# Will this change to a Trainium2 kernel pass its check?

The kernel runs 3 model parts in a row (mamba780, stable3, mt5d) on the 8 cores of one Trainium2 chip. It is written with Tile and Bass and kept as a source tree under src/, which a build step joins into one file. The check builds it, runs it in the instruction-level simulator with the race detector on, and compares the outputs with a reference. The source before the change passes.

## The change

~~~diff
--- a/src/main.py
+++ b/src/main.py
@@ -23,9 +23,5 @@
         for loads in (mamba_plan.small_loads, stable_plan.small_loads):
             for name, pieces in loads(k):
                 k.stream.start(name, pieces, "scalar")
-        consts.make(k)
-        consts.make_late(k)
-        schedule.mamba(k)
-        schedule.stable(k)
-        schedule.mt5(k)
+        schedule.run(k)
 
--- a/src/mamba780/inproj.py
+++ b/src/mamba780/inproj.py
@@ -1,23 +1,28 @@
 from src.common import pe
 from src.common.base import F32, FN, P
-from src.mamba780.config import CC, HEADS, KC, PIECE, T, UC
+from src.mamba780.config import CC, HEADS, KC, PIECE, PIECES, T, UC
 def steps(k):
     ps = k.bank(6, (P, HEADS), F32, "m_ps_dt")
     pe.chain(k, ps[:], [(k["m_ht"][:, c, :], k["m_wdt"][:, c, :]) for c in range(KC)])
     return ps
-def project(k, ps, name, chunks):
-    for c in range(KC):
-        for m in range(chunks):
-            opens = c == 0 and m % 4 == 0
-            weight = k[f"{name}{c // PIECE}"][:, c % PIECE, m * P : (m + 1) * P]
-            k.nc.tensor.matmul(ps[:, m, :], weight, k["m_ht"][:, c, :], start=opens, stop=c == KC - 1, skip_group_check=True)
+class Projection:
+    def __init__(self, k, name, bank, chunks):
+        self.k, self.name, self.chunks = k, name, chunks
+        self.ps = k.bank(bank, (P, chunks, T), F32, "ps_" + name)
+    def add(self, n):
+        k, weight = self.k, self.k[f"{self.name}{n}"]
+        for c in range(PIECE):
+            for m in range(self.chunks):
+                opens = n == 0 and c == 0 and m % 4 == 0
+                closes = n == PIECES - 1 and c == PIECE - 1
+                k.nc.tensor.matmul(self.ps[:, m, :], weight[:, c, m * P : (m + 1) * P], k["m_ht"][:, n * PIECE + c, :], start=opens, stop=closes, skip_group_check=True)
 def channels(k):
-    ps = k.bank(0, (P, UC, T), F32, "m_ps_u")
-    project(k, ps, "m_wu", UC)
-    k.nc.scalar.copy(k["m_ut"][:, :2, 3 : 3 + T], ps[:, :2, :])
-    k.nc.vector.tensor_copy(k["m_ut"][:, 2:, 3 : 3 + T], ps[:, 2:, :])
+    return Projection(k, "m_wu", 0, UC)
 def gate(k):
-    ps = k.bank(2, (P, CC, T), F32, "m_ps_z")
-    project(k, ps, "m_wz", CC)
-    k.nc.scalar.activation(out=k["m_gate"][:], in_=ps[:], func=FN.Silu)
+    return Projection(k, "m_wz", 2, CC)
+def keep_channels(k, u):
+    k.nc.scalar.copy(k["m_ut"][:, 4:, 3 : 3 + T], u.ps[:, 4:, :])
+    k.nc.vector.tensor_copy(k["m_ut"][:, :4, 3 : 3 + T], u.ps[:, :4, :])
+def keep_gate(k, z):
+    k.nc.scalar.activation(out=k["m_gate"][:], in_=z.ps[:], func=FN.Silu)
 
--- a/src/mamba780/norm.py
+++ b/src/mamba780/norm.py
@@ -1,25 +1,27 @@
 from src.common import pe
-from src.common.base import ALU, BF16, F32, FN, P, spread
+from src.common.base import ALU, BF16, F32, P, spread
 from src.common.norms import rms_scale
-from src.mamba780.config import CC, CH, D, EPS, HEADS, KC, T, TAPS, UC
-def vectors(k):
-    nc = k.nc
+from src.mamba780.config import CC, EPS, HEADS, KC, T, TAPS, UC
+def spread_vectors(k):
     ps = k.bank(3, (P, 3 * HEADS), F32, "m_ps_vec")
     pe.chain(k, ps[:], [(k["ones"][:1, :], k["m_small"][:])])
-    nc.vector.tensor_copy(k["m_vec"][:], ps[:])
+    k.nc.vector.tensor_copy(k["m_vec"][:], ps[:])
+def diagonals(k):
+    nc = k.nc
     for half in range(2):
         rows = slice(64 * half, 64 * half + 64)
-        nc.vector.tensor_copy(k["m_scol"][rows, :], k["m_vec"][rows, 2 * HEADS + half :: 2])
-    col = k.bank(7, (P, 2, 512), BF16, "m_ps_col")
+        nc.gpsimd.tensor_copy(k["m_scol"][rows, :], k["m_vec"][rows, 2 * HEADS + half :: 2])
+    col = k.bank(7, (P, UC, TAPS), BF16, "m_ps_tap")
     for m in range(UC):
-        pe.flip(k, col[:, 0, TAPS * m : TAPS * m + TAPS], k["m_taps"][:, m * P : (m + 1) * P])
-    pe.flip(k, col[:, 1, :CC], k["m_go"][:])
-    nc.vector.tensor_copy(k["m_tcol"][:], col[:, 0, : UC * TAPS].rearrange("p (m j) -> p m j", j=TAPS))
-    nc.vector.tensor_copy(k["m_gcol"][:], col[:, 1, :CC])
+        pe.flip(k, col[:, m, :], k["m_taps"][:, m * P : (m + 1) * P])
+    nc.vector.tensor_copy(k["m_tcol"][:], col[:])
     for m in range(UC):
         nc.gpsimd.tensor_tensor(out=k["m_diag"][:, m], in0=spread(k["ident"][:], 1, TAPS), in1=spread(k["m_tcol"][:, m], 2, P), op=ALU.mult)
     nc.gpsimd.tensor_tensor(out=k["m_sdiag"][:], in0=spread(k["ident"][:], 1, CC), in1=spread(k["m_scol"][:], 2, P), op=ALU.mult)
-    nc.gpsimd.memset(k["m_ut"][:, :, :3], 0.0)
+def gain_columns(k):
+    col = k.bank(7, (P, CC), BF16, "m_ps_go")
+    pe.flip(k, col[:], k["m_go"][:])
+    k.nc.vector.tensor_copy(k["m_gcol"][:], col[:])
 def norm(k):
     nc = k.nc
     rms_scale(k, k["m_scale"][:], k["m_x"][:], k["m_junk"][:], EPS)
--- a/src/mamba780/outproj.py
+++ b/src/mamba780/outproj.py
@@ -33,7 +33,7 @@
         nc.vector.bn_stats(out=stat[:, 6 * n : 6 * n + 6], in_=out[:, a:b])
 def hand_over(k, every):
     exchange.gather(k, every[:].bitcast(F32), k["m_out"][FIRST:].bitcast(F32))
-    pe.warm(k, 4, k["m_mg"][:].rearrange("p c t -> p (c t)"), WARM)
+    pe.warm(k, 4, k["m_out"][:, :OUT], 2 * WARM)
 def store(k, every):
     first, out = k["m_first"], k.outs[0].rearrange("p (r n) -> p r n", r=8)
     k.nc.gpsimd.dma_start(out=out[FIRST:], in_=every[:, :, :OUT])
--- a/src/mamba780/plan.py
+++ b/src/mamba780/plan.py
@@ -6,21 +6,21 @@
     ("m_xs", (P, OUT), BF16, "boot", "mamba_out"),
     ("m_small", (1, 3 * HEADS), BF16, "boot", "mamba_in"),
     ("m_ga", (P, KC), BF16, "boot", "mamba_norm"),
-    ("m_go", (CC, P), BF16, "boot", "mamba_in"),
-    ("m_taps", (TAPS, UC * P), BF16, "boot", "mamba_in"),
+    ("m_go", (CC, P), BF16, "boot", "mamba_mix"),
+    ("m_taps", (TAPS, UC * P), BF16, "boot", "mamba_decay"),
     ("m_wdt", (P, KC, HEADS), BF16, "boot", "mamba_in"),
-    *((f"m_wu{n}", (P, PIECE, UC * P), BF16, "boot", "mamba_in") for n in range(PIECES)),
-    *((f"m_wz{n}", (P, PIECE, CH), BF16, "boot", "mamba_in") for n in range(PIECES)),
+    *((f"m_wu{n}", (P, PIECE, UC * P), BF16, "boot", "mamba_decay") for n in range(PIECES)),
+    *((f"m_wz{n}", (P, PIECE, CH), BF16, "boot", "mamba_mix") for n in range(PIECES)),
     ("m_wo", (P, CC, D), BF16, "boot", "mamba_out"),
     ("m_junk", (P, D), BF16, "mamba_norm", "mamba_norm"),
     ("m_xn", (P, D), BF16, "mamba_norm", "mamba_norm"),
     ("m_scale", (P, 1), F32, "mamba_norm", "mamba_norm"),
-    ("m_ht", (P, KC, T), BF16, "mamba_norm", "mamba_in"),
+    ("m_ht", (P, KC, T), BF16, "mamba_norm", "mamba_mix"),
     ("m_vec", (P, 3 * HEADS), F32, "mamba_norm", "mamba_decay"),
     ("m_gcol", (P, CC), F32, "mamba_norm", "mamba_mix"),
-    ("m_tcol", (P, UC, TAPS), BF16, "mamba_norm", "mamba_in"),
+    ("m_tcol", (P, UC, TAPS), BF16, "mamba_norm", "mamba_decay"),
     ("m_diag", (P, UC, TAPS, P), BF16, "mamba_norm", "mamba_conv"),
-    ("m_scol", (P, CC), F32, "mamba_norm", "mamba_in"),
+    ("m_scol", (P, CC), F32, "mamba_norm", "mamba_decay"),
     ("m_sdiag", (P, CC, P), BF16, "mamba_norm", "mamba_mix"),
     ("m_ut", (P, UC, T + 4), BF16, "boot", "mamba_conv"),
     ("m_gate", (P, CC, T), F32, "mamba_in", "mamba_mix"),
@@ -52,10 +52,11 @@
     yield "m_ga", one(i["mamba780_g_a"][:].rearrange("(p c) -> p c", p=P))
     yield "m_wdt", one(i["mamba780_w_dt"][:, :].rearrange("(p c) n -> p c n", p=P))
     yield "m_wz0", one(wz[:, parts[0], :])
+    taps = i["mamba780_taps"]
     for n, part in enumerate(parts):
         yield f"m_wu{n}", [(at[:, :, :CH], wu[:, part, ds(pid * CH, CH)]), (at[:, :, CH:], wu[:, part, 8 * CH :])]
-    taps = i["mamba780_taps"]
-    yield "m_taps", [(at[:, :CH], taps[:, ds(pid * CH, CH)]), (at[:, CH:], taps[:, 8 * CH :])]
+        if n == 0:
+            yield "m_taps", [(at[:, :CH], taps[:, ds(pid * CH, CH)]), (at[:, CH:], taps[:, 8 * CH :])]
     for n, part in enumerate(parts[1:]):
         yield f"m_wz{n + 1}", one(wz[:, part, :])
     yield "m_go", one(i["mamba780_g_o"][:].rearrange("(c p) -> c p", p=P))
--- a/src/schedule.py
+++ b/src/schedule.py
@@ -1,5 +1,5 @@
-from src.common import pe
-from src.common.base import F32, P
+from src.common import consts, pe
+from src.common.base import ENGINE, F32, P
 from src.mamba780 import conv, decay, inproj
 from src.mamba780 import mix as mamba_mix
 from src.mamba780 import norm as mamba_norm
@@ -15,23 +15,32 @@
     "mt5_self", "mt5_cross", "mt5_ffn", "end",
 ]
 def mamba(k):
-    pe.warm(k, 7, k["ones"][:], 36)
+    pe.warm(k, 7, k["ones"][:], 20)
     swap = mamba_out.open_exchange(k)
     k.enter("mamba_norm")
     mamba_norm.norm(k)
     k.enter("mamba_in")
-    dt = inproj.steps(k)
-    mamba_norm.vectors(k)
+    mamba_norm.spread_vectors(k)
+    steps = inproj.steps(k)
+    u, z = inproj.channels(k), inproj.gate(k)
+    z.add(0)
     k.enter("mamba_decay")
-    decay.step_sizes(k, dt)
+    decay.step_sizes(k, steps)
+    u.add(0)
+    mamba_norm.diagonals(k)
     decay.fades(k)
-    inproj.channels(k)
-    inproj.gate(k)
+    u.add(1)
+    u.add(2)
+    inproj.keep_channels(k, u)
     k.enter("mamba_conv")
+    z.add(1)
     conv.conv(k)
     k.enter("mamba_mix")
     mamba_mix.links(k)
     mamba_mix.values(k)
+    z.add(2)
+    inproj.keep_gate(k, z)
+    mamba_norm.gain_columns(k)
     mamba_mix.mix(k)
     k.enter("mamba_out")
     mamba_out.shares(k, swap)
@@ -47,17 +56,28 @@
     k.enter("stable_pairs")
     qkv.query(k)
     values.clear_pad(k)
+    k.enter("stable_t0")
+    first = [scores.products(k, 0, a) for a in range(2)]
+    scores.sums(k, 0, 0, first[0])
+    qkv.key_and_value(k)
+    scores.sums(k, 0, 1, first[1])
+    scores.softmax(k, 0)
     mix = k.bank(7, (P, HEADS * B), F32, "s_ps_mix")
-    for t in range(TILES):
-        k.enter(f"stable_t{t}")
+    for t in range(1, TILES + 1):
+        if t < TILES:
+            k.enter(f"stable_t{t}")
+            first = [scores.products(k, t, 0)]
+        values.weights(k, t - 1)
+        if t < TILES:
+            first.append(scores.products(k, t, 1))
+            for a in range(2):
+                scores.sums(k, t, a, first[a])
+        values.turn(k, t - 1)
+        if t < TILES:
+            scores.softmax(k, t)
+        values.mix(k, t - 1, mix)
         if t == 1:
             mamba_out.store(k, k["s_y0"])
-        s = scores.scores(k, t)
-        if t == 0:
-            qkv.key_and_value(k)
-        scores.softmax(k, t, s)
-        values.weights(k, t)
-        values.mix(k, t, mix)
     values.finish(k, mix)
     k.enter("stable_out")
     stable_out.send(k)
@@ -73,4 +93,11 @@
     cross.run(k)
     k.enter("mt5_ffn")
     ffn.run(k)
+def run(k):
+    with k.tc.manual_schedule(engines={ENGINE.PE, ENGINE.Activation, ENGINE.DVE, ENGINE.Pool}):
+        consts.make(k)
+        consts.make_late(k)
+        mamba(k)
+        stable(k)
+        mt5(k)
 
--- a/src/stable3/norm.py
+++ b/src/stable3/norm.py
@@ -42,7 +42,7 @@
             else:
                 nc.vector.tensor_scalar(out=out, in0=in_, scalar1=gain, scalar2=bias, op0=ALU.mult, op1=ALU.add)
 def plain_row(k):
-    nc, x = k.nc, k["s_x2"]
-    nc.gpsimd.tensor_copy(x[:, :WIDE].rearrange("p (r n) -> p r n", n=OUT), k["s_y0"][:, :, :OUT])
-    nc.gpsimd.tensor_copy(x[:, WIDE:], x[:, : D - WIDE])
+    act, x = k.nc.scalar, k["s_x2"]
+    act.copy(x[:, :WIDE].rearrange("p (r n) -> p r n", n=OUT), k["s_y0"][:, :, :OUT])
+    act.copy(x[:, WIDE:], x[:, : D - WIDE])
 
--- a/src/stable3/plan.py
+++ b/src/stable3/plan.py
@@ -7,9 +7,9 @@
     ("s_g", (2 * KC, P), BF16, "boot", "stable_norm"),
     ("s_turn", (1, 2 * TURN), BF16, "boot", "stable_norm"),
     ("s_wq", (P, KC, CH), BF16, "boot", "stable_pairs"),
-    ("s_wk", (P, KC, CH), BF16, "mamba_hand", "stable_t0"),
+    ("s_wk", (P, KC, CH), BF16, "stable_norm", "stable_t0"),
     ("s_wv", (P, KC, CH), BF16, "stable_norm", "stable_t0"),
-    *((f"s_k{t}{a}", (P, HALF, E), BF16, "stable_norm", f"stable_t{t}") for t in range(TILES) for a in range(2)),
+    *((f"s_k{t}{a}", (P, HALF, E), BF16, ("boot", "mamba_hand")[a] if t == 0 else "stable_norm", f"stable_t{t}") for t in range(TILES) for a in range(2)),
     *((f"s_v{t}{a}", (P, FILLED), BF16, "stable_norm" if t < 2 else "stable_t1", f"stable_t{t}") for t in range(TILES) for a in range(2)),
     ("s_wo", (E, 32, CH), BF16, "stable_t1", "stable_out"),
     ("s_gb", (P, 2, KC), F32, "mamba_norm", "stable_norm"),
@@ -37,13 +37,15 @@
 ]
 def loads(k):
     i = k.ins
-    for n in "qkv":
-        yield f"s_w{n}", [(at[:], i[f"stable3_w_{n}"][:, :].rearrange("(c p) n -> p c n", p=P))]
     past = i["stable3_k_past"].rearrange("b h s e -> (b h) s e").rearrange("(t p) s e -> t p s e", p=P)
     keys = [(f"s_k{t}{a}", [(at[:], past[t, :, a * HALF : (a + 1) * HALF, :])]) for t in range(TILES) for a in range(2)]
+    new = [(f"s_w{n}", [(at[:], i[f"stable3_w_{n}"][:, :].rearrange("(c p) n -> p c n", p=P))]) for n in "qkv"]
     past = i["stable3_v_past"].rearrange("b h (p i) e -> (b h p) (i e)", i=GROUP).rearrange("(o p) n -> p o n", p=P)
     values = [(f"s_v{n // 2}{n % 2}", [(at[:], past[:, n * BLOCK : (n + 1) * BLOCK, :])]) for n in range(2 * TILES)]
-    yield from keys[:4]
+    yield new[0]
+    yield from keys[:2]
+    yield from new[1:]
+    yield from keys[2:4]
     yield from values[:2]
     yield from keys[4:]
     yield from values[2:]
--- a/src/stable3/qkv.py
+++ b/src/stable3/qkv.py
@@ -2,7 +2,7 @@
 from src.common.base import ALU, AX, F32, P, spread
 from src.stable3.config import B, CH, E, HEADS, KC, TILES, TURN
 def project(k, n):
-    ps = k.bank(n + 1, (B, CH), F32, "s_ps_qkv")
+    ps = k.bank((1, 6, 7)[n], (B, CH), F32, "s_ps_qkv")
     pe.chain(k, ps[:], [(k["s_ht"][:, c, :], k["s_w" + "qkv"[n]][:, c, :]) for c in range(KC)])
     k.nc.scalar.copy(k["s_qkv"][:, n, :], ps[:])
 def pairs(k, first, count):
--- a/src/stable3/scores.py
+++ b/src/stable3/scores.py
@@ -1,24 +1,22 @@
 from src.common import pe
 from src.common.base import ALU, AX, F32, FN, P, spread
 from src.stable3.config import E, HALF, RUN, SCALE
-def scores(k, t):
-    nc = k.nc
-    q = spread(k["s_q"][:, t, :], 1, HALF)
-    for a in range(2):
-        prod = k[f"s_prod{a}"]
-        nc.vector.tensor_tensor(out=prod[:], in0=k[f"s_k{t}{a}"][:], in1=q, op=ALU.mult)
-        ps = k.bank(2 * a, (P, 2, 512), F32, "s_ps_s")
-        part = HALF // 2
-        for g in range(2):
-            rows = prod[:, g * part : (g + 1) * part]
-            out = ps[:, g, : part * RUN].rearrange("p (s e) -> p s e", e=RUN)
-            pe.chain(k, out, [(k["ident"][:], rows[:, :, e : e + RUN]) for e in range(0, E, RUN)])
-        sums = k["s_s"][:, t, a * HALF : (a + 1) * HALF].rearrange("p (g s) -> p g s", g=2)
-        nc.vector.tensor_reduce(out=sums, in_=ps[:, :, : part * RUN].rearrange("p g (s e) -> p g s e", e=RUN), axis=AX.X, op=ALU.add)
-    return k["s_s"][:, t, :]
-def softmax(k, t, s):
+def products(k, t, a):
+    prod, part = k[f"s_prod{a}"], HALF // 2
+    k.nc.vector.tensor_tensor(out=prod[:], in0=k[f"s_k{t}{a}"][:], in1=spread(k["s_q"][:, t, :], 1, HALF), op=ALU.mult)
+    ps = k.bank(2 * a, (P, 2, 512), F32, "s_ps_s")
+    for g in range(2):
+        rows = prod[:, g * part : (g + 1) * part]
+        out = ps[:, g, : part * RUN].rearrange("p (s e) -> p s e", e=RUN)
+        pe.chain(k, out, [(k["ident"][:], rows[:, :, e : e + RUN]) for e in range(0, E, RUN)])
+    return ps
+def sums(k, t, a, ps):
+    part = HALF // 2
+    out = k["s_s"][:, t, a * HALF : (a + 1) * HALF].rearrange("p (g s) -> p g s", g=2)
+    k.nc.vector.tensor_reduce(out=out, in_=ps[:, :, : part * RUN].rearrange("p g (s e) -> p g s e", e=RUN), axis=AX.X, op=ALU.add)
+def softmax(k, t):
     nc, soft = k.nc, k["s_soft"][:, t]
-    new = k["s_new"][:, t : t + 1]
+    s, new = k["s_s"][:, t, :], k["s_new"][:, t : t + 1]
     top, shift, total, fresh = (soft[:, n : n + 1] for n in range(4))
     nc.vector.tensor_reduce(out=top, in_=s, axis=AX.X, op=ALU.max)
     nc.vector.tensor_scalar(out=shift, in0=top, scalar1=new, scalar2=-SCALE, op0=ALU.max, op1=ALU.mult)
--- a/src/stable3/values.py
+++ b/src/stable3/values.py
@@ -3,18 +3,17 @@
 from src.stable3.config import BLOCK, E, FILLED, GROUP, HEADS, S
 def weights(k, t):
     nc, soft = k.nc, k["s_soft"][:, t]
-    inverse = soft[:, 4:5]
-    pm = k[f"s_pm{t % 2}"]
-    p = k["s_p"][:, t, :].rearrange("m (p i) -> m i p", i=GROUP)
+    inverse, p = soft[:, 4:5], k["s_p"][:, t, :]
+    nc.vector.tensor_scalar(out=p, in0=p, scalar1=inverse, scalar2=None, op0=ALU.mult)
+    out = k[f"s_pm{t % 2}"][:].rearrange("m i (g p) -> m i g p", g=GROUP)
     mask = spread(spread(k["octet"][:], 1, GROUP), 3, S // GROUP)
-    out = pm[:].rearrange("m i (g p) -> m i g p", g=GROUP)
-    nc.vector.tensor_scalar(out=k["s_p"][:, t, :], in0=k["s_p"][:, t, :], scalar1=inverse, scalar2=None, op0=ALU.mult)
-    nc.vector.tensor_tensor(out=out, in0=spread(p, 2, GROUP), in1=mask, op=ALU.mult)
+    nc.vector.tensor_tensor(out=out, in0=spread(p.rearrange("m (p i) -> m i p", i=GROUP), 2, GROUP), in1=mask, op=ALU.mult)
+    nc.vector.tensor_scalar(out=k["s_vs"][:, t, :E], in0=k["s_vn"][:, t, :], scalar1=soft[:, 3:4], scalar2=inverse, op0=ALU.mult, op1=ALU.mult)
+def turn(k, t):
     ps = k.bank(4 + t % 2, (P, GROUP, P), BF16, "s_ps_pt")
     for i in range(GROUP):
-        pe.flip(k, ps[:, i, :], pm[:, i, :])
-    nc.scalar.copy(k[f"s_pt{t % 2}"][:], ps[:])
-    nc.vector.tensor_scalar(out=k["s_vs"][:, t, :E], in0=k["s_vn"][:, t, :], scalar1=soft[:, 3:4], scalar2=inverse, op0=ALU.mult, op1=ALU.mult)
+        pe.flip(k, ps[:, i, :], k[f"s_pm{t % 2}"][:, i, :])
+    k.nc.scalar.copy(k[f"s_pt{t % 2}"][:], ps[:])
 def mix(k, t, ps):
     pe.chain(k, ps[:, t * P : (t + 1) * P], [(k["s_vs"][:, t, :], k["ident"][:])], first=t == 0, last=False)
     pt = k[f"s_pt{t % 2}"]
~~~

## Review

The old schedule runs weights and mix of step t inside stage stable_t{t}; the changed one runs them after entering stable_t{t+1}, save for the last step, after which no further stable_t stage is entered. Which tiles of src/stable3/plan.py end at stable_t{t}, and which open at stable_t1 and stable_t2?

~~~text
$ cat -n src/stable3/plan.py | sed -n '1,54p'
1	from src.common.base import BF16, F32, P, at
2	from src.mamba780.config import SLOT
3	from src.stable3.config import B, BLOCK, CH, D, E, FILLED, GROUP, HALF, HEADS, KC, S, TILES, TURN, WIDE
4	ROWS = [
5	    ("s_y0", (B, 8, SLOT), BF16, "mamba_hand", "stable_t1"),
6	    ("s_x2", (B, D), BF16, "stable_norm", "stable_out"),
7	    ("s_g", (2 * KC, P), BF16, "boot", "stable_norm"),
8	    ("s_turn", (1, 2 * TURN), BF16, "boot", "stable_norm"),
9	    ("s_wq", (P, KC, CH), BF16, "boot", "stable_pairs"),
10	    ("s_wk", (P, KC, CH), BF16, "mamba_hand", "stable_t0"),
11	    ("s_wv", (P, KC, CH), BF16, "stable_norm", "stable_t0"),
12	    *((f"s_k{t}{a}", (P, HALF, E), BF16, "stable_norm", f"stable_t{t}") for t in range(TILES) for a in range(2)),
13	    *((f"s_v{t}{a}", (P, FILLED), BF16, "stable_norm" if t < 2 else "stable_t1", f"stable_t{t}") for t in range(TILES) for a in range(2)),
14	    ("s_wo", (E, 32, CH), BF16, "stable_t1", "stable_out"),
15	    ("s_gb", (P, 2, KC), F32, "mamba_norm", "stable_norm"),
16	    ("s_cs", (P, 2, 2 * TURN), F32, "mamba_norm", "stable_t0"),
17	    ("s_stat", (B, 27, 6), F32, "mamba_hand", "stable_norm"),
18	    ("s_mean", (B, 4), F32, "mamba_hand", "stable_norm"),
19	    ("s_xn", (B, WIDE), BF16, "mamba_hand", "stable_norm"),
20	    ("s_ht", (P, KC, B), BF16, "mamba_hand", "stable_t0"),
21	    ("s_qkv", (B, 3, CH), BF16, "stable_pairs", "stable_t0"),
22	    ("s_rot", (P, 2, TILES, 2 * TURN), F32, "stable_pairs", "stable_t0"),
23	    ("s_q", (P, TILES, E), BF16, "stable_pairs", "stable_t2"),
24	    ("s_kn", (P, TILES, E), F32, "stable_t0", "stable_t0"),
25	    ("s_vn", (P, TILES, E), F32, "stable_t0", "stable_t2"),
26	    ("s_new", (P, TILES), F32, "stable_t0", "stable_t2"),
27	    *((f"s_prod{a}", (P, HALF, E), BF16, "stable_pairs", "stable_t2") for a in range(2)),
28	    ("s_s", (P, TILES, S), F32, "stable_t0", "stable_t2"),
29	    ("s_soft", (P, TILES, 8), F32, "stable_t0", "stable_t2"),
30	    ("s_p", (P, TILES, S), BF16, "stable_t0", "stable_t2"),
31	    *((f"s_{n}{a}", (P, GROUP, P), BF16, "stable_t0", "stable_t2") for n in ("pm", "pt") for a in range(2)),
32	    ("s_vs", (P, TILES, P), BF16, "stable_t0", "stable_t2"),
33	    ("s_mix", (E, HEADS, B), BF16, "stable_t2", "stable_out"),
34	    ("s_all", (E, 8, HEADS * B), BF16, "stable_t1", "stable_out"),
35	    ("s_out", (B, CH), BF16, "stable_out", "stable_out"),
36	    ("s_every", (B, 8, CH), BF16, "stable_out", "mt5_self"),
37	]
38	def loads(k):
39	    i = k.ins
40	    for n in "qkv":
41	        yield f"s_w{n}", [(at[:], i[f"stable3_w_{n}"][:, :].rearrange("(c p) n -> p c n", p=P))]
42	    past = i["stable3_k_past"].rearrange("b h s e -> (b h) s e").rearrange("(t p) s e -> t p s e", p=P)
43	    keys = [(f"s_k{t}{a}", [(at[:], past[t, :, a * HALF : (a + 1) * HALF, :])]) for t in range(TILES) for a in range(2)]
44	    past = i["stable3_v_past"].rearrange("b h (p i) e -> (b h p) (i e)", i=GROUP).rearrange("(o p) n -> p o n", p=P)
45	    values = [(f"s_v{n // 2}{n % 2}", [(at[:], past[:, n * BLOCK : (n + 1) * BLOCK, :])]) for n in range(2 * TILES)]
46	    yield from keys[:4]
47	    yield from values[:2]
48	    yield from keys[4:]
49	    yield from values[2:]
50	    yield "s_wo", [(at[:], i["stable3_w_o"][:, :].rearrange("(h e) n -> e h n", e=E))]
51	def small_loads(k):
52	    i = k.ins
53	    yield "s_g", [(at[n * KC : (n + 1) * KC], i[f"stable3_{name}_a"][:].rearrange("(c p) -> c p", p=P)) for n, name in enumerate("gb")]
54	    yield "s_turn", [(at[:, :TURN], i["stable3_cos"][:, :]), (at[:, TURN:], i["stable3_sin"][:, :])]
~~~

The plan shows s_v00 and s_v01 ending at stable_t0, while s_v20 and s_wo open at stable_t1. What are the mamba780 constants (T, HEADS, CC, UC, KC, PIECE, SLOT)?

~~~text
$ cat -n src/mamba780/config.py | sed -n '1,24p'
1	from src.common.base import ALL
2	T, D, INNER, STATE = 128, 1536, 3072, 128
3	KC = D // 128
4	PIECES = 3
5	PIECE = KC // PIECES
6	HEADS, E = 6, 64
7	CH = HEADS * E
8	CC = CH // 128
9	UC = CC + 2
10	TAPS = 4
11	OUT = D // 8
12	EPS = 1e-5
13	PARTS = ((0, 64), (64, 192))
14	SLOT = OUT + 24
15	PACK = OUT + 2
16	SHARDS = {
17	    "mamba780_w_z": (None, ALL),
18	    "mamba780_w_dt": (None, ALL),
19	    "mamba780_dt_bias": (ALL,),
20	    "mamba780_a_log": (ALL,),
21	    "mamba780_skip": (ALL,),
22	    "mamba780_g_o": (ALL,),
23	    "mamba780_w_o": (ALL, None),
24	}
~~~

The mamba780 constants decide the bank spans of the two projections. Which bank numbers and pe.warm targets appear over the whole of src/, so that the long-lived z and u projections can be compared with them?

~~~text
$ grep -rnE 'bank\(|pe\.warm|\.bank|def (warm|flip|chain)|psum' src
src/stable3/norm.py:8:    g = k.bank(6, (P, 2 * KC), BF16, "s_ps_g")
src/stable3/norm.py:11:    ps = k.bank(6, (P, 2 * TURN), F32, "s_ps_turn")
src/stable3/norm.py:34:        ps = k.bank(bank, (P, b - a, B), BF16, "s_ps_ht")
src/stable3/values.py:13:    ps = k.bank(4 + t % 2, (P, GROUP, P), BF16, "s_ps_pt")
src/stable3/outproj.py:8:    ps = k.bank(0, (B, CH), F32, "s_ps_out")
src/stable3/scores.py:10:        ps = k.bank(2 * a, (P, 2, 512), F32, "s_ps_s")
src/stable3/qkv.py:5:    ps = k.bank(n + 1, (B, CH), F32, "s_ps_qkv")
src/stable3/qkv.py:9:    ps = k.bank(4, (P, TILES, 512), F32, "s_ps_pair")
src/mamba780/mix.py:5:    ps = k.bank(7, (P, T), F32, "m_ps_link")
src/mamba780/mix.py:9:    ps = k.bank(3, (P, CC, P), BF16, "m_ps_val")
src/mamba780/mix.py:17:    ps = k.bank(6, (P, CC, T), F32, "m_ps_mix")
src/mamba780/mix.py:26:    ss = k.bank(7, (P, 1), F32, "m_ps_ss")
src/mamba780/norm.py:7:    ps = k.bank(3, (P, 3 * HEADS), F32, "m_ps_vec")
src/mamba780/norm.py:13:    col = k.bank(7, (P, 2, 512), BF16, "m_ps_col")
src/mamba780/norm.py:29:        ps = k.bank(4 + half, (P, KC // 2, T), BF16, "m_ps_ht")
src/mamba780/inproj.py:5:    ps = k.bank(6, (P, HEADS), F32, "m_ps_dt")
src/mamba780/inproj.py:15:    ps = k.bank(0, (P, UC, T), F32, "m_ps_u")
src/mamba780/inproj.py:20:    ps = k.bank(2, (P, CC, T), F32, "m_ps_z")
src/mamba780/decay.py:17:    run = k.bank(6, (P, HEADS), F32, "m_ps_run")
src/mamba780/decay.py:20:    ps = k.bank(4, (P, HEADS, T), F32, "m_ps_fade")
src/mamba780/conv.py:5:    ps = k.bank(0, (P, UC, T), F32, "m_ps_conv")
src/mamba780/outproj.py:15:        ps = k.bank(n, (T, PAIR), F32, "m_ps_share")
src/mamba780/outproj.py:22:    pe.warm(k, 4, k["m_mg"][:].rearrange("p c t -> p (c t)"), WARM)
src/mamba780/outproj.py:27:    ps = k.bank(0, (T, OUT), F32, "m_ps_out")
src/mamba780/outproj.py:36:    pe.warm(k, 4, k["m_mg"][:].rearrange("p c t -> p (c t)"), WARM)
src/schedule.py:18:    pe.warm(k, 7, k["ones"][:], 36)
src/schedule.py:50:    mix = k.bank(7, (P, HEADS * B), F32, "s_ps_mix")
src/common/arena.py:40:        self.psum = stack.enter_context(self.tc.psum_pool(name="banks", bufs=1))
src/common/arena.py:46:    def bank(self, first, shape, dtype, name):
src/common/arena.py:49:        return self.psum.tile(list(shape), dtype, name=f"{name}_{n}", offset=first * BANK)
src/common/pe.py:2:def chain(k, out, pairs, first=True, last=True):
src/common/pe.py:6:def warm(k, bank, view, n):
src/common/pe.py:7:    ps = k.bank(bank, (P, view.shape[-1]), F32, "warm")
src/common/pe.py:10:def flip(k, out, in_):
src/common/kernel.py:9:    def bank(self, *args):
src/common/kernel.py:10:        return self.arena.bank(*args)
src/mt5d/selfattn.py:14:    v = k.bank(2, (T, CH), F32, "t_ps_v")
src/mt5d/selfattn.py:17:    s = k.bank(3, (T, HEADS, T), F32, "t_ps_s")
src/mt5d/selfattn.py:21:    pt = k.bank(4, (T, HEADS, T), BF16, "t_ps_pt")
src/mt5d/selfattn.py:22:    mix = k.bank(5, (P, 2, T), F32, "t_ps_mix")
(51 lines in all)
~~~

With T 128, CC 3 and UC 5, the z sums fill bank 2 alone and the u sums banks 0 and 1; none of the other mamba780 banks printed before keep_gate lies on bank 2. The change drops the m_ut memset in norm.py. Does a complete list of memset and m_ut lines over src/ show any writer of m_ut columns 0 to 2 besides norm.py line 22?

~~~text
$ grep -rnE 'm_ut|memset|memzero' src
src/stable3/values.py:28:    k.nc.gpsimd.memset(k["s_vs"][:, :, E:], 0.0)
src/mamba780/norm.py:22:    nc.gpsimd.memset(k["m_ut"][:, :, :3], 0.0)
src/mamba780/inproj.py:17:    k.nc.scalar.copy(k["m_ut"][:, :2, 3 : 3 + T], ps[:, :2, :])
src/mamba780/inproj.py:18:    k.nc.vector.tensor_copy(k["m_ut"][:, 2:, 3 : 3 + T], ps[:, 2:, :])
src/mamba780/plan.py:25:    ("m_ut", (P, UC, T + 4), BF16, "boot", "mamba_conv"),
src/mamba780/conv.py:7:        pe.chain(k, ps[:, m, :], [(k["m_diag"][:, m, j, :], k["m_ut"][:, m, j : j + T]) for j in range(TAPS)])
src/common/consts.py:14:    k.nc.gpsimd.memset(out, keep)
src/common/consts.py:18:    k.nc.gpsimd.memset(k["ones"][:], 1.0)
src/common/consts.py:20:        k.nc.gpsimd.memset(k["eps"][:, n : n + 1], value)
src/mt5d/memory.py:6:    k.nc.gpsimd.memset(k["t_mix"][:], 0.0)
~~~

The complete m_ut list is to be judged with what a missing write means. How does lib/concourse report reads of memory that nothing wrote: is it a build refusal, a simulator error or poisoned data?

~~~text
$ grep -rnE '[Uu]ninit|unwritten|never written|not been written|before (it )?(was|is|being) written|read before' lib/concourse
(library or docs, not printed)
~~~

How does docs/ describe a pool tile whose offset overlaps an earlier one, and its release?

~~~text
$ grep -rnE 'manual_schedule|overlap|released|uninit|unwritten|poison' docs
(library or docs, not printed)
~~~

The complete list shows norm.py line 22 as the one writer of m_ut columns 0 to 2, and bass_interp_rust.pyi lines 453 to 465 point to a simulator check, on by default, for unwritten or foreign bytes. docs/trainium-docs/programming-models/02-tile.md line 48 speaks of overlapping offsets: what does it say of a displaced tile?

~~~text
$ cat -n docs/trainium-docs/programming-models/02-tile.md | sed -n '46,68p'
(library or docs, not printed)
~~~

Does src/mamba780/conv.py feed the three leading columns of m_ut to the tensor engine in every tap chain, with no writer of its own?

~~~text
$ cat -n src/mamba780/conv.py | sed -n '1,9p'
1	from src.common import pe
2	from src.common.base import F32, FN, P
3	from src.mamba780.config import T, TAPS, UC
4	def conv(k):
5	    ps = k.bank(0, (P, UC, T), F32, "m_ps_conv")
6	    for m in range(UC):
7	        pe.chain(k, ps[:, m, :], [(k["m_diag"][:, m, j, :], k["m_ut"][:, m, j : j + T]) for j in range(TAPS)])
8	    k.nc.scalar.activation(out=k["m_us"][:, 3:, :], in_=ps[:, 3:, :], func=FN.Silu)
9	    k.nc.scalar.activation(out=k["m_us"][:, :3, :], in_=ps[:, :3, :], func=FN.Silu)
~~~

conv.py settles the reader side of m_ut. The page's line 48 still needs weighing against the placement of s_v00. Which tiles does src/stable3/values.py read in mix, so that the reads of s_v00 after entering stable_t1 are certain?

~~~text
$ cat -n src/stable3/values.py | sed -n '1,30p'
1	from src.common import pe
2	from src.common.base import ALU, BF16, F32, P, spread
3	from src.stable3.config import BLOCK, E, FILLED, GROUP, HEADS, S
4	def weights(k, t):
5	    nc, soft = k.nc, k["s_soft"][:, t]
6	    inverse = soft[:, 4:5]
7	    pm = k[f"s_pm{t % 2}"]
8	    p = k["s_p"][:, t, :].rearrange("m (p i) -> m i p", i=GROUP)
9	    mask = spread(spread(k["octet"][:], 1, GROUP), 3, S // GROUP)
10	    out = pm[:].rearrange("m i (g p) -> m i g p", g=GROUP)
11	    nc.vector.tensor_scalar(out=k["s_p"][:, t, :], in0=k["s_p"][:, t, :], scalar1=inverse, scalar2=None, op0=ALU.mult)
12	    nc.vector.tensor_tensor(out=out, in0=spread(p, 2, GROUP), in1=mask, op=ALU.mult)
13	    ps = k.bank(4 + t % 2, (P, GROUP, P), BF16, "s_ps_pt")
14	    for i in range(GROUP):
15	        pe.flip(k, ps[:, i, :], pm[:, i, :])
16	    nc.scalar.copy(k[f"s_pt{t % 2}"][:], ps[:])
17	    nc.vector.tensor_scalar(out=k["s_vs"][:, t, :E], in0=k["s_vn"][:, t, :], scalar1=soft[:, 3:4], scalar2=inverse, op0=ALU.mult, op1=ALU.mult)
18	def mix(k, t, ps):
19	    pe.chain(k, ps[:, t * P : (t + 1) * P], [(k["s_vs"][:, t, :], k["ident"][:])], first=t == 0, last=False)
20	    pt = k[f"s_pt{t % 2}"]
21	    for o in range(2 * BLOCK):
22	        v, first, at = k[f"s_v{t}{o // BLOCK}"], o * GROUP, o % BLOCK * GROUP * E
23	        for i in range(GROUP):
24	            a = at + i * E
25	            w = min(P, FILLED - a)
26	            pe.chain(k, ps[:w, t * P + first : t * P + first + GROUP], [(v[:, a : a + w], pt[:, i, first : first + GROUP])], first=False)
27	def clear_pad(k):
28	    k.nc.gpsimd.memset(k["s_vs"][:, :, E:], 0.0)
29	def finish(k, ps):
30	    k.nc.vector.tensor_copy(k["s_mix"][:], ps[:E].rearrange("e (b h) -> e h b", h=HEADS))
~~~

values.py line 26 reads s_v00 in mix, and the page says an overlapping tile's first write waits for the last use of the earlier tile, which keeps s_v00 intact. bass_interp_rust.pyi lines 453 to 465 hold the simulator's check: what exactly does it raise on, and is it on by default?

~~~text
$ cat -n lib/concourse/bass_interp_rust.pyi | sed -n '448,470p'
(library or docs, not printed)
~~~

The stub's comment decides how a read of m_ut columns 0 to 2 ends. In src/stable3/qkv.py, does the pairs bank 4 to 6 open after the projections on banks 6 and 7 were copied, so that no cycle stops the build first?

~~~text
$ cat -n src/stable3/qkv.py | sed -n '1,35p'
1	from src.common import pe
2	from src.common.base import ALU, AX, F32, P, spread
3	from src.stable3.config import B, CH, E, HEADS, KC, TILES, TURN
4	def project(k, n):
5	    ps = k.bank(n + 1, (B, CH), F32, "s_ps_qkv")
6	    pe.chain(k, ps[:], [(k["s_ht"][:, c, :], k["s_w" + "qkv"[n]][:, c, :]) for c in range(KC)])
7	    k.nc.scalar.copy(k["s_qkv"][:, n, :], ps[:])
8	def pairs(k, first, count):
9	    ps = k.bank(4, (P, TILES, 512), F32, "s_ps_pair")
10	    row = ps[:, :, : count * E].rearrange("p t (n e) -> p t n e", e=E)
11	    for t in range(TILES):
12	        pe.chain(k, row[:, t], [(k["pick"][:, t, h, :], k["s_qkv"][:, first : first + count, h * E : (h + 1) * E]) for h in range(HEADS)])
13	    return row
14	def rotate(k, row, out):
15	    nc, rot, cs = k.nc, k["s_rot"], k["s_cs"]
16	    lo, hi, turn = slice(0, TURN), slice(TURN, 2 * TURN), slice(0, 2 * TURN)
17	    def table(n, part):
18	        return spread(cs[:, n, part], 1, TILES)
19	    nc.scalar.copy(out[:, :, 2 * TURN :], row[:, :, 2 * TURN :])
20	    nc.vector.tensor_tensor(out=rot[:, 0], in0=row[:, :, turn], in1=table(0, turn), op=ALU.mult)
21	    nc.vector.tensor_tensor(out=rot[:, 1, :, lo], in0=row[:, :, hi], in1=table(1, lo), op=ALU.mult)
22	    nc.vector.tensor_tensor(out=rot[:, 1, :, hi], in0=row[:, :, lo], in1=table(1, hi), op=ALU.mult)
23	    nc.vector.tensor_tensor(out=out[:, :, turn], in0=rot[:, 0], in1=rot[:, 1], op=ALU.add)
24	def query(k):
25	    project(k, 0)
26	    rotate(k, pairs(k, 0, 1)[:, :, 0], k["s_q"])
27	def key_and_value(k):
28	    nc = k.nc
29	    project(k, 1)
30	    project(k, 2)
31	    row = pairs(k, 1, 2)
32	    rotate(k, row[:, :, 0], k["s_kn"])
33	    nc.scalar.copy(k["s_vn"][:], row[:, :, 1])
34	    nc.vector.tensor_tensor(out=k["s_kn"][:], in0=k["s_kn"][:], in1=k["s_q"][:], op=ALU.mult)
35	    nc.vector.tensor_reduce(out=k["s_new"][:], in_=k["s_kn"][:], axis=AX.X, op=ALU.add)
~~~

The bank order in qkv.py bears on a deadlock before the simulator. conv.py line 7 against the removed norm.py line 22 is settled. Does the check stop at the unwritten m_ut columns, or does a cycle stop the build first?

## Verdict

1. The change fixes four engines' order, splits the projections, delays values.mix by one step, moves loads and drops norm.py line 22, the memset of m_ut[:, :, :3].
2. m_ut: the complete m_ut and memset list shows that line as the one writer of columns 0 to 2. keep_channels writes columns 3 to 130. conv.py line 7 still reads j to j+127 for j = 0 to 3, so the matmuls for j = 0, 1, 2 read them. The stub's lines 461 to 463 say that such reads raise by default. This likely fires.
3. Mamba banks: z is on 2, u on 0 and 1. Before keep_gate the others are 3, 4 to 5, 6 and 7; conv takes 0 to 1 after keep_channels. Closed.
4. Stable banks: the key and value projections use 6 and 7; pairs (4 to 6) follows their copies, and mix opens bank 7 afterwards. Closed.
5. s_v00 ends at stable_t1's entry in the plan, yet mix(0) reads it later (values.py line 22). 02-tile.md line 48 makes the first write of a tile on those bytes wait for the last use. Likely closed.
6. No cycle was found. The missing memset weighs most: likely a bad read at conv.

Forecast: bad read.

## The check

~~~text
tile_stack_mamba780_stable3_mt5d.py: 34 modules, 1066 lines
E   concourse.bass_interp.WorkerFailure: Worker process crashed during simulation: 1 (exit code 1), 2 (exit code 1), 3 (exit code 1), 4 (exit code 1), 5 (exit code 1), 6 (exit code 1), 7 (exit code 1), 8 (exit code 1)
E   Worker 1 raised RuntimeError: Attempt to read data for sbuf tensor m_ut_426 (id: 46) accessed memory that's partially uninitialized [len(self.mem_ids) = 150]
E   caused by RuntimeError: in instruction I-442: OpDebugInfo(OpDebugInfoData { op_name: None, tensorizer_id: None, filename: Some("tile_stack_mamba780_stable3_mt5d.py"), lineno: Some(192), bass_funcname: Some("common_pe__chain"), kernel_name: Some("test_tile_stack_mamba780_stable3_mt5d:timed_kernel"), 
E   (The other workers' errors are in this exception's `raised`, and on stderr.)
1 failed
~~~

## Finding the cause

The run answered the question: the build passed and the simulator stopped on a partially uninitialized read of m_ut in common_pe__chain, as the dropped memset implies. In the changed src/mamba780/norm.py, where on Pool can the clearing of columns 0 to 2 stand ahead of the m_diag products?

~~~text
$ cat -n src/mamba780/norm.py | sed -n '1,36p'
1	from src.common import pe
2	from src.common.base import ALU, BF16, F32, P, spread
3	from src.common.norms import rms_scale
4	from src.mamba780.config import CC, EPS, HEADS, KC, T, TAPS, UC
5	def spread_vectors(k):
6	    ps = k.bank(3, (P, 3 * HEADS), F32, "m_ps_vec")
7	    pe.chain(k, ps[:], [(k["ones"][:1, :], k["m_small"][:])])
8	    k.nc.vector.tensor_copy(k["m_vec"][:], ps[:])
9	def diagonals(k):
10	    nc = k.nc
11	    for half in range(2):
12	        rows = slice(64 * half, 64 * half + 64)
13	        nc.gpsimd.tensor_copy(k["m_scol"][rows, :], k["m_vec"][rows, 2 * HEADS + half :: 2])
14	    col = k.bank(7, (P, UC, TAPS), BF16, "m_ps_tap")
15	    for m in range(UC):
16	        pe.flip(k, col[:, m, :], k["m_taps"][:, m * P : (m + 1) * P])
17	    nc.vector.tensor_copy(k["m_tcol"][:], col[:])
18	    for m in range(UC):
19	        nc.gpsimd.tensor_tensor(out=k["m_diag"][:, m], in0=spread(k["ident"][:], 1, TAPS), in1=spread(k["m_tcol"][:, m], 2, P), op=ALU.mult)
20	    nc.gpsimd.tensor_tensor(out=k["m_sdiag"][:], in0=spread(k["ident"][:], 1, CC), in1=spread(k["m_scol"][:], 2, P), op=ALU.mult)
21	def gain_columns(k):
22	    col = k.bank(7, (P, CC), BF16, "m_ps_go")
23	    pe.flip(k, col[:], k["m_go"][:])
24	    k.nc.vector.tensor_copy(k["m_gcol"][:], col[:])
25	def norm(k):
26	    nc = k.nc
27	    rms_scale(k, k["m_scale"][:], k["m_x"][:], k["m_junk"][:], EPS)
28	    nc.vector.tensor_scalar(out=k["m_xn"][:], in0=k["m_x"][:], scalar1=k["m_scale"][:], scalar2=None, op0=ALU.mult)
29	    xn = k["m_xn"][:].rearrange("t (p c) -> t c p", c=KC)
30	    for half in range(2):
31	        ps = k.bank(4 + half, (P, KC // 2, T), BF16, "m_ps_ht")
32	        a = half * KC // 2
33	        for c in range(KC // 2):
34	            pe.flip(k, ps[:, c, :], xn[:, a + c, :])
35	        g = k["m_ga"][:, a : a + KC // 2]
36	        nc.vector.tensor_tensor(out=k["m_ht"][:, a : a + KC // 2, :], in0=ps[:], in1=spread(g, 2, T), op=ALU.mult)
~~~

The changed norm.py lines 9 to 20 answer where: right after line 10, before the Pool copies that need m_vec and the products that need m_tcol. The memset reads no other tile. Does the kernel pass once these columns are cleared again, or does a second fault stand behind the stopped read?

The message names tensor m_ut as partially uninitialized, read by an instruction from common_pe__chain. conv.py line 7 feeds pe.chain with m_ut[:, m, j : j + T] for j from 0 to TAPS - 1, so the slices for j = 0, 1 and 2 include columns below 3. The two copies in keep_channels write columns 3 to 3 + T - 1 and nothing below. The old norm.py line 22 cleared columns 0 to 2 with a gpsimd memset; the change split vectors into spread_vectors, diagonals and gain_columns and carried that line into none of them. The complete list of m_ut lines before the change showed no other writer of these columns. The causal padding of the convolution was therefore never written.

~~~diff
--- a/src/mamba780/norm.py
+++ b/src/mamba780/norm.py
@@ -8,6 +8,7 @@
     k.nc.vector.tensor_copy(k["m_vec"][:], ps[:])
 def diagonals(k):
     nc = k.nc
+    nc.gpsimd.memset(k["m_ut"][:, :, :3], 0.0)
     for half in range(2):
         rows = slice(64 * half, 64 * half + 64)
         nc.gpsimd.tensor_copy(k["m_scol"][rows, :], k["m_vec"][rows, 2 * HEADS + half :: 2])
~~~

The uninitialized read of m_ut should go away, since Tile orders the memset on gpsimd before the conv matmuls. The check likely passes; the open points, the collective waits in the fixed engine order and the reordered loads, could still show a second fault.

~~~text
tile_stack_mamba780_stable3_mt5d.py: 34 modules, 1067 lines
Relative error of output 0 in the simulator: 4.145e-03
Relative error of output 1 in the simulator: 5.260e-03
Relative error of output 2 in the simulator: 8.105e-03
1 passed
~~~

## Why

The change split vectors in src/mamba780/norm.py into spread_vectors, diagonals and gain_columns, and none of the three kept the gpsimd memset of m_ut[:, :, :3]. The copies in keep_channels write m_ut from column 3 on, while conv in src/mamba780/conv.py reads slices starting at columns 0, 1, 2 and 3. The run stopped in common_pe__chain with m_ut partially uninitialized. Putting that memset back at the head of diagonals, with no other edit, made the check pass, so the runs isolate this cause. To carry away: in the source before the change and in the version that passed, a memset wrote columns 0 to 2 of m_ut and copies wrote the later columns that conv reads; the version without that memset failed at the read.

Read before the verdict: src/stable3/plan.py:1-54, src/mamba780/config.py:1-24, docs/trainium-docs/programming-models/02-tile.md:46-68, src/mamba780/conv.py:1-9, src/stable3/values.py:1-30, lib/concourse/bass_interp_rust.pyi:448-470, src/stable3/qkv.py:1-35.
